# Will this change to a Trainium2 kernel pass its check?

The kernel runs 3 model parts in a row (dcn, ernie, nllbd) on the 8 cores of one Trainium2 chip. It is written with Tile and Bass and kept as a source tree under src/, which a build step joins into one file. The check builds it, runs it in the instruction-level simulator with the race detector on, and compares the outputs with a reference. The source before the change passes.

## The change

~~~diff
--- a/src/plan.py
+++ b/src/plan.py
@@ -14,8 +14,10 @@
     ("end", 182, 182),
 ]
 NORMS = [
-    ("ernie.x1.b", 102, 134), ("ernie.x1.c", 131, 157), ("ernie.out.b", 154, 169), ("ernie.out.c", 166, 185),
-    ("end.fill", 182, 182),
+    ("ernie.x1.b", 102, 134), ("ernie.x1.c", 131, 157),
+]
+ENDS = [
+    ("ernie.out.b", 154, 169), ("ernie.out.c", 166, 185), ("end.fill", 182, 182),
 ]
 ATTENTION = [
     ("ernie.attn.e", 73, 86), ("ernie.attn.b", 83, 99), ("ernie.o.b", 96, 109), ("ernie.attn.c", 106, 130),
@@ -25,7 +27,7 @@
     ("ernie.qkv.e", 63, 76), ("ernie.qkv.b", 73, 86), ("ernie.qkv.c", 83, 109), ("nllbd.ckv", 106, 123),
     ("ernie.up.b", 120, 148), ("ernie.down.b", 145, 157), ("ernie.up.c", 154, 163), ("ernie.down.c", 160, 182),
 ]
-STAGES = [Stage(*s, chain) for chain, stages in enumerate((LONG, NORMS, ATTENTION, LIGHT)) for s in stages]
+STAGES = [Stage(*s, chain) for chain, stages in enumerate((LONG, NORMS, ENDS, ATTENTION, LIGHT)) for s in stages]
 FIRST, LAST = "dcn.in", "end"
 GROUPS = [*dcn.GROUPS, *ernie.GROUPS, *nllbd.GROUPS]
 LANDING = "dcn.in"
--- a/src/schedule.py
+++ b/src/schedule.py
@@ -131,25 +131,28 @@
     yield from columns.add(kit, ps, name, kit.sb("nllbd.x")[:])
     yield from columns.gather(kit, name)
 def chains(kit) -> list[Chain]:
-    every = (norm_chain(kit, kit.ring(5, 1)), long_chain(kit), attention_chain(kit, kit.ring(0, 3)), light_chain(kit, kit.ring(3, 2)))
+    some, attends, light = kit.ring(5, 1), kit.ring(0, 3), kit.ring(3, 2)
+    every = (norm_chain(kit, some), long_chain(kit), end_chain(kit, some), attention_chain(kit, attends), light_chain(kit, light))
     return [Chain(rank, groups) for rank, groups in enumerate(every)]
+def in_warm_bank(kit, name: str, groups):
+    kit.warm_bank_taken = True
+    yield from kit.stage(name, groups)
+    kit.warm_bank_taken = False
 def norm_chain(kit, ring):
+    for c in (B, C):
+        yield from kit.net.landed(f"ernie.osum.in.{c.name}")
+        yield from in_warm_bank(kit, f"ernie.x1.{c.name}", oproj.norm(kit, ring, c))
+def end_chain(kit, ring):
     landed = kit.net.landed
-    def stage(name: str, groups):
-        kit.warm_bank_taken = True
-        yield from kit.stage(name, groups)
-        kit.warm_bank_taken = False
-    for c in (B, C):
-        yield from landed(f"ernie.osum.in.{c.name}")
-        yield from stage(f"ernie.x1.{c.name}", oproj.norm(kit, ring, c))
+    yield AFTER, "ernie.x1.c"
     yield from landed("ernie.part.in.b")
-    yield from stage("ernie.out.b", ernie_leave.run(kit, ring, B))
+    yield from in_warm_bank(kit, "ernie.out.b", ernie_leave.run(kit, ring, B))
     for name in ("out1.e", "out1.b"):
         yield POOL, 0.1
         kit.outputs[name].send()
         kit.outputs[name].own()
     yield from landed("ernie.part.in.c")
-    yield from stage("ernie.out.c", ernie_leave.run(kit, ring, C))
+    yield from in_warm_bank(kit, "ernie.out.c", ernie_leave.run(kit, ring, C))
     yield POOL, 0.1
     kit.outputs["out1.c"].send()
     kit.outputs["out1.c"].own()
~~~

## Review

The diff splits the norm chain into a norm chain and an end chain that share one ring of banks and the warm_bank_taken flag. What do the stage windows and the chain numbers in src/plan.py decide about memory and order?

~~~text
$ cat -n src/plan.py | sed -n '1,80p'
1	from dataclasses import replace
2	from src.common import consts
3	from src.common.arena import Stage
4	from src.dcn import plan as dcn
5	from src.ernie import plan as ernie
6	from src.nllbd import plan as nllbd
7	LONG = [
8	    ("dcn.in", 0, 8), ("dcn.c0", 8, 13), ("dcn.d1", 12, 22), ("dcn.d2", 21, 36), ("dcn.c1", 25, 36),
9	    ("dcn.d3", 35, 40), ("dcn.c2", 39, 52), ("ernie.norm", 51, 63), ("nllbd.mem", 60, 66), ("ernie.qkv.a", 63, 72),
10	    ("ernie.attn.a", 69, 75), ("ernie.o.a", 72, 78), ("ernie.x1.a", 75, 87), ("ernie.up.a", 84, 97),
11	    ("ernie.down.a", 94, 99), ("ernie.out.a", 96, 106), ("nllbd.in", 103, 121), ("nllbd.qkv", 118, 124),
12	    ("nllbd.attn", 121, 129), ("nllbd.o", 126, 135), ("nllbd.cq", 132, 147), ("nllbd.cattn", 144, 154),
13	    ("nllbd.co", 151, 161), ("nllbd.up", 158, 176), ("nllbd.down", 173, 179), ("nllbd.out", 176, 182),
14	    ("end", 182, 182),
15	]
16	NORMS = [
17	    ("ernie.x1.b", 102, 134), ("ernie.x1.c", 131, 157), ("ernie.out.b", 154, 169), ("ernie.out.c", 166, 185),
18	    ("end.fill", 182, 182),
19	]
20	ATTENTION = [
21	    ("ernie.attn.e", 73, 86), ("ernie.attn.b", 83, 99), ("ernie.o.b", 96, 109), ("ernie.attn.c", 106, 130),
22	    ("ernie.o.c", 127, 182),
23	]
24	LIGHT = [
25	    ("ernie.qkv.e", 63, 76), ("ernie.qkv.b", 73, 86), ("ernie.qkv.c", 83, 109), ("nllbd.ckv", 106, 123),
26	    ("ernie.up.b", 120, 148), ("ernie.down.b", 145, 157), ("ernie.up.c", 154, 163), ("ernie.down.c", 160, 182),
27	]
28	STAGES = [Stage(*s, chain) for chain, stages in enumerate((LONG, NORMS, ATTENTION, LIGHT)) for s in stages]
29	FIRST, LAST = "dcn.in", "end"
30	GROUPS = [*dcn.GROUPS, *ernie.GROUPS, *nllbd.GROUPS]
31	LANDING = "dcn.in"
32	LANDINGS = [s.name for s in (*dcn.landings(LANDING), *ernie.landings(LANDING), *nllbd.landings(LANDING))]
33	def slots():
34	    shared = [*consts.slots(FIRST, LAST, "ernie.qkv.c", "ernie.norm"), *(slot for group in GROUPS for slot in group.slots())]
35	    return shared + dcn.slots() + dcn.landings(LANDING) + ernie.slots() + ernie.landings(LANDING) + nllbd.slots() + nllbd.landings(LANDING)
36	def loads():
37	    d, e, n = dcn.loads(), ernie.loads(), nllbd.loads()
38	    held = lambda event, *groups: [replace(load, after=event) for group in groups for load in group]
39	    return [
40	        *d["c0"], *d["cols"],
41	        *held("dcn.x", d["d1"][:1]), *d["d1"][1:], *d["d2"][:1], *d["c1"], *d["two"], *d["d2"][1:], *d["d3"], *d["rows"][:1], *d["c2"], *d["rows"][1:],
42	        *e["cols"], *e["rope"], *n["vectors"][:1], *n["vectors"][2:], *e["heads"], *n["memory"],
43	        *held("ernie.hT.all.a", e["out"], n["vectors"][1:2], e["up"], e["down"]),
44	        *held("ernie.h2T.all.a", n["narrow"], n["out"]),
45	        *held("nllbd.in", n["mlp"]),
46	    ]
~~~

The windows are ernie.x1.c at 131-157 and ernie.out.b at 154-169, and a stage now takes chain 2 for ernie.out.b, ernie.out.c and end.fill. Where does src/schedule.py start and merge the chains?

~~~text
$ cat -n src/schedule.py | sed -n '1,80p'
1	from src import plan
2	from src.common import consts, exchange, outputs
3	from src.common.dims import D, SHARE
4	from src.common.kit import Kit
5	from src.common.mm import warm
6	from src.common.vectors import Vectors
7	from src.common.model import PE, POOL
8	from src.common.norms import root
9	from src.common.weave import AFTER, Chain, weave
10	from src.dcn import cross, deep, pairs, tail
11	from src.dcn import enter as dcn_enter
12	from src.ernie import attention, mlp, oproj, qkv, rope
13	from src.ernie import enter as ernie_enter
14	from src.ernie import leave as ernie_leave
15	from src.ernie.config import A, B, C, QUERIES
16	from src.nllbd import attend, columns, memory, narrow
17	from src.nllbd import enter as nllbd_enter
18	from src.nllbd import leave as nllbd_leave
19	from src.nllbd import mlp as nllbd_mlp
20	OUTPUTS = {"out0": (4, SHARE), "out1.a": (1, SHARE // 2), "out1.e": (1, SHARE // 2), "out1.b": (1, SHARE), "out1.c": (1, SHARE)}
21	EXCHANGES = {
22	    "ernie.hT.all.a": 8.0, "ernie.osum.in.a": 6.0, "ernie.h2T.all.a": 5.2, "ernie.part.in.a": 5.2,
23	    "nllbd.in": 5.5, "nllbd.part.in.o": 4.8, "nllbd.x.all.o": 4.8, "nllbd.part.in.co": 4.8, "nllbd.x.all.co": 4.8,
24	    "nllbd.part.in.down": 4.4,
25	}
26	LATE = {"ernie.part.in.b": 8.0, "ernie.part.in.c": 6.5}
27	def run(tc, ins, outs) -> None:
28	    with tc.sbuf_pool(name="sbuf", bufs=1) as sbuf, tc.psum_pool(name="psum", bufs=1) as psum, tc.manual_schedule():
29	        kit = Kit(tc, ins, outs, sbuf, psum, plan.STAGES, plan.slots(), plan.loads())
30	        kit.vec = Vectors(kit, plan.GROUPS)
31	        landings = {name: kit.sb(name)[:] for name in plan.LANDINGS}
32	        landings |= {name: outputs.landing(kit, name, *sizes) for name, sizes in OUTPUTS.items()}
33	        with exchange.opened(kit, landings) as kit.net:
34	            dcn(kit)
35	            kit.exchanges, kit.late, kit.outputs = EXCHANGES, LATE, make_outputs(kit)
36	            weave(kit, chains(kit))
37	            kit.enter("end.fill")
38	            kit.outputs["out1.c"].finish(fence=True)
39	            nllbd_leave.finish(kit)
40	        kit.enter("end")
41	        print("LOG", kit.model.free[PE], [(n, round(t, 1)) for n, t in kit.log])
42	def make_outputs(kit) -> dict:
43	    y0, ya, yb, yc = (kit.sb(name) for name in ("dcn.y", "ernie.y.a", "ernie.y.b", "ernie.y.c"))
44	    half, out = SHARE // 2, lambda name, *args, **more: outputs.Output(kit, name, *args, **more)
45	    every = [
46	        out("out0", y0[:], 0, 0, blocks=4, pieces=4),
47	        out("out1.a", ya[:], 1, 0, part=(1, 2)),
48	        out("out1.e", yb[:half, :], 1, 0, part=(0, 2)),
49	        out("out1.b", yb[half:, :], 1, 1),
50	        out("out1.c", yc[:], 1, 2),
51	    ]
52	    return {o.name: o for o in every}
53	def dcn(kit) -> None:
54	    consts.make(kit)
55	    dcn_enter.load(kit)
56	    kit.enter("dcn.in")
57	    warm(kit, 60)
58	    turns = kit.ring(2, 4)
59	    dcn_enter.turned(kit, turns, 0)
60	    kit.enter("dcn.c0")
61	    tiles = cross.start(kit, kit.ring(0, 2))
62	    dcn_enter.turned(kit, turns, 1)
63	    dcn_enter.own_channels(kit)
64	    kit.vec.turn("dcn.cols", kit.ring(6, 1))
65	    cross.run(kit, 0, tiles)
66	    kit.enter("dcn.d1")
67	    deep.first(kit, kit.ring(2, 4))
68	    kit.net.swapped("dcn.x1T.other", "dcn.h1T.other.0", "dcn.h1T.other.1")
69	    kit.enter("dcn.d2")
70	    sums = deep.start_second(kit, kit.ring(2, 2))
71	    kit.enter("dcn.c1")
72	    cross.run(kit, 1, pairs.banks(kit.ring(0, 2), 4))
73	    deep.second(kit, sums)
74	    kit.enter("dcn.d3")
75	    sums = deep.last(kit, kit.ring(4, 4))
76	    kit.net.swapped("dcn.x2T.other", "dcn.sum.in")
77	    kit.enter("dcn.c2")
78	    root(kit, kit.sb("fence")[:1, 1:2], 1)
79	    tail.cross(kit, kit.ring(0, 4))
80	    tail.total(kit, sums)
~~~

The windows in src/plan.py were shown, but not yet the code that runs the chains. What do the remaining lines of src/schedule.py show of the chains, their waits and their order?

~~~text
$ cat -n src/schedule.py | sed -n '81,160p'
81	    tail.norm(kit)
82	    rope.double(kit)
83	    warm(kit, 40)
84	    kit.vec.turn("ernie.cols", kit.ring(3, 1))
85	    kit.model.reset()
86	    tail.finish(kit, sums)
87	def long_chain(kit):
88	    high, stage, landed = kit.ring(6, 2), kit.stage, kit.net.landed
89	    y0, y1a = kit.outputs["out0"], kit.outputs["out1.a"]
90	    kit.hooks = {
91	        "ernie.hT.all.a": [lambda: ernie_enter.gather(kit, 1)],
92	        "ernie.osum.in.a": [lambda: ernie_enter.gather(kit, 2)],
93	        "ernie.h2T.all.a": [lambda: y0.send(2)],
94	        "nllbd.in": [lambda: y0.send(1)],
95	        "nllbd.x.all.o": [y0.send, y1a.send, y1a.own, y0.finish, y1a.finish],
96	    }
97	    yield from stage("ernie.norm", ernie_enter.run(kit, kit.ring(0, 4)))
98	    yield from rope.tables(kit, kit.ring(2, 2))
99	    yield PE, 0.2
100	    kit.vec.turn("nllbd.turned", kit.ring(7, 1))
101	    yield from stage("nllbd.mem", memory.turned(kit, kit.ring(0, 2)))
102	    yield from stage("ernie.qkv.a", qkv.run(kit, high, QUERIES["a"]))
103	    yield from stage("ernie.attn.a", attention.attend(kit, "a", (0,), high, high, high))
104	    yield from stage("ernie.o.a", oproj.run(kit, high, A))
105	    yield from stage("ernie.x1.a", oproj.norm(kit, high, A))
106	    yield PE, 0.2
107	    kit.vec.turn("nllbd.norms", high)
108	    yield from stage("ernie.up.a", mlp.up(kit, high, A))
109	    yield from stage("ernie.down.a", mlp.down(kit, high, A))
110	    y0.own()
111	    yield from stage("ernie.out.a", ernie_leave.run(kit, high, A))
112	    yield from stage("nllbd.in", nllbd_enter.send(kit))
113	    halves, stats = yield from nllbd_enter.begin(kit)
114	    yield from narrow.norm(kit, high, halves, stats, "a")
115	    yield from columns.start(kit)
116	    yield from stage("nllbd.qkv", narrow.qkv(kit, high))
117	    yield from stage("nllbd.attn", attend.own(kit, high))
118	    yield from stage("nllbd.o", residual(kit, high, "o"))
119	    yield from stage("nllbd.cq", narrow.norm(kit, high, *columns.gathered(kit, "o"), "c"))
120	    yield from narrow.cross_q(kit, high)
121	    yield AFTER, "nllbd.ckv"
122	    yield from stage("nllbd.cattn", attend.cross(kit, high))
123	    yield from stage("nllbd.co", residual(kit, high, "co"))
124	    yield from stage("nllbd.up", narrow.norm(kit, high, *columns.gathered(kit, "co"), "m"))
125	    yield from nllbd_mlp.up(kit, high)
126	    yield from stage("nllbd.down", nllbd_mlp.down(kit, high))
127	    ps = yield from columns.bias(kit, high, "down")
128	    yield from stage("nllbd.out", nllbd_leave.run(kit, ps))
129	def residual(kit, ring, name: str):
130	    ps = yield from columns.bias(kit, ring, name)
131	    yield from columns.add(kit, ps, name, kit.sb("nllbd.x")[:])
132	    yield from columns.gather(kit, name)
133	def chains(kit) -> list[Chain]:
134	    every = (norm_chain(kit, kit.ring(5, 1)), long_chain(kit), attention_chain(kit, kit.ring(0, 3)), light_chain(kit, kit.ring(3, 2)))
135	    return [Chain(rank, groups) for rank, groups in enumerate(every)]
136	def norm_chain(kit, ring):
137	    landed = kit.net.landed
138	    def stage(name: str, groups):
139	        kit.warm_bank_taken = True
140	        yield from kit.stage(name, groups)
141	        kit.warm_bank_taken = False
142	    for c in (B, C):
143	        yield from landed(f"ernie.osum.in.{c.name}")
144	        yield from stage(f"ernie.x1.{c.name}", oproj.norm(kit, ring, c))
145	    yield from landed("ernie.part.in.b")
146	    yield from stage("ernie.out.b", ernie_leave.run(kit, ring, B))
147	    for name in ("out1.e", "out1.b"):
148	        yield POOL, 0.1
149	        kit.outputs[name].send()
150	        kit.outputs[name].own()
151	    yield from landed("ernie.part.in.c")
152	    yield from stage("ernie.out.c", ernie_leave.run(kit, ring, C))
153	    yield POOL, 0.1
154	    kit.outputs["out1.c"].send()
155	    kit.outputs["out1.c"].own()
156	    yield AFTER, "nllbd.part.in.down.sent"
157	    for name in ("out1.e", "out1.b"):
158	        kit.outputs[name].finish(fence=True)
159	def attention_chain(kit, ring):
160	    stage = kit.stage
~~~

Lines 136-158 ran the two x1 stages and the two out stages strictly in turn. src/schedule.py imports AFTER, Chain and weave from src/common/weave.py, and the new line yields AFTER with ernie.x1.c. How does the weave choose between chains, and what event satisfies that AFTER?

~~~text
$ cat -n src/common/weave.py | sed -n '1,80p'
1	from src.common.mm import DUMMY, warm
2	from src.common.model import BAR, FAST, PE, is_ap
3	AFTER = "after"
4	PATIENCE = 0.3
5	ENOUGH = 1.25
6	DEMAND = 2000.0
7	DELAY = 0.25
8	SAME = 0.12
9	def straight(groups):
10	    while True:
11	        try:
12	            next(groups)
13	        except StopIteration as end:
14	            return end.value
15	class Chain:
16	    def __init__(self, rank: int, groups):
17	        self.rank, self.groups, self.done, self.group = rank, groups, False, None
18	    def trace(self) -> None:
19	        self.group = next(self.groups, None)
20	        self.done = self.group is None
21	    def start(self, model, flags: set) -> float:
22	        engine, *rest = self.group
23	        if engine == AFTER:
24	            return 0.0 if rest[0] in flags else float("inf")
25	        return max([model.free[engine]] + [model.when_written(x) if is_ap(x) else x.when_free(model) for x in rest[1:]])
26	def weave(kit, chains: list[Chain]) -> None:
27	    model = kit.model
28	    for chain in chains:
29	        chain.trace()
30	    while any(not c.done for c in chains):
31	        waiting = [(c.start(model, kit.flags), c.rank, c) for c in chains if not c.done]
32	        start, rank, chain = min(waiting, key=lambda w: w[:2])
33	        assert start < float("inf"), [(c.rank, c.group) for c in chains]
34	        engine, *rest = chain.group
35	        if engine != AFTER:
36	            for other_start, other_rank, other in waiting:
37	                patience = min(PATIENCE, rest[0]) if other.group[0] == engine else SAME
38	                if other_rank < rank and other.group[0] != AFTER and other_start < start + patience:
39	                    start, chain = other_start, other
40	                    break
41	            model.now = start
42	            if chain.group[0] == PE:
43	                top_up(kit, start)
44	        chain.trace()
45	def top_up(kit, start: float) -> None:
46	    model = kit.model
47	    missing = ENOUGH * BAR - model.work(start)
48	    if missing > 0 and model.work(start, real=True) > DEMAND and not kit.warm_bank_taken:
49	        room = start - model.free[PE] + DELAY
50	        warm(kit, int(min(room / (DUMMY * FAST), missing / DUMMY + 1)))
~~~

src/plan.py builds Stage from src/common/arena.py with a chain number. The change puts three stages in a chain of their own and raises the numbers of the ATTENTION and LIGHT stages by one. How does the arena use windows and chain numbers to place slots?

~~~text
$ cat -n src/common/arena.py | sed -n '1,80p'
1	from dataclasses import dataclass
2	from src.common.dims import BANK, BANKS, P, size_of
3	ALIGN = 32
4	MARGINS = ((16.0, 20.0), (12.0, 15.0), (8.0, 15.0), (5.0, 12.0), (1.0, 10.0))
5	@dataclass(frozen=True)
6	class Stage:
7	    name: str
8	    start: float
9	    end: float
10	    chain: int = 0
11	@dataclass(frozen=True)
12	class Slot:
13	    name: str
14	    shape: tuple
15	    dtype: object
16	    born: str
17	    dies: str
18	    copies: int = 1
19	    @property
20	    def stride(self) -> int:
21	        n = size_of(self.dtype)
22	        for d in self.shape[1:]:
23	            n *= d
24	        return -(-n // ALIGN) * ALIGN
25	    @property
26	    def nbytes(self) -> int:
27	        return self.stride * self.copies
28	def place(slots: list[Slot], stages: list[Stage], margins=MARGINS[-1]) -> tuple[dict[str, int], int]:
29	    near, far = margins
30	    at = {s.name: (i, s) for i, s in enumerate(stages)}
31	    life = {}
32	    for s in slots:
33	        (a, born), (b, dies) = at[s.born], at[s.dies]
34	        assert s.name not in life and born.start <= dies.end, s.name
35	        life[s.name] = (a, born, b, dies)
36	    def before(x, y) -> bool:
37	        (_, _, end, dies), (start, born, _, _) = x, y
38	        if dies.chain == born.chain:
39	            return end < start and dies.end + near <= born.start
40	        return dies.end + far <= born.start
41	    def apart(x, y) -> bool:
42	        return before(x, y) or before(y, x)
43	    done: list[tuple[int, int, tuple]] = []
44	    offsets = {}
45	    for slot in sorted(slots, key=lambda s: (-s.nbytes, life[s.name][0], life[s.name][2])):
46	        mine = life[slot.name]
47	        busy = sorted((lo, hi) for lo, hi, other in done if not apart(mine, other))
48	        start = 0
49	        for lo, hi in busy:
50	            if start + slot.nbytes <= lo:
51	                break
52	            start = max(start, hi)
53	        offsets[slot.name] = start
54	        done.append((start, start + slot.nbytes, mine))
55	    return offsets, max(hi for _, hi, _ in done)
56	class Ring:
57	    def __init__(self, arena: "Arena", first: int, count: int, more: tuple = ()):
58	        assert first + count <= BANKS
59	        self.arena, self.banks, self.count, self.turn = arena, [*range(first, first + count), *more], count + len(more), 0
60	    def next(self, shape, dtype, name: str = "ps"):
61	        nbytes = size_of(dtype)
62	        for d in shape[1:]:
63	            nbytes *= d
64	        wide = -(-nbytes // BANK)
65	        if self.turn % self.count + wide > self.count:
66	            self.turn = 0
67	        bank = self.banks[self.turn % self.count]
68	        self.turn = (self.turn + wide) % self.count
69	        return self.arena.bank(bank, shape, dtype, name)
70	class Arena:
71	    def __init__(self, sbuf, psum, slots: list[Slot], stages: list[Stage], limit: int):
72	        self.sbuf, self.psum = sbuf, psum
73	        self.slots = {s.name: s for s in slots}
74	        for margins in MARGINS:
75	            self.offsets, self.total = place(slots, stages, margins)
76	            if self.total <= limit:
77	                break
78	        assert self.total <= limit, f"the plan takes {self.total} bytes of a partition, {limit} are there"
79	        self.tiles: dict[tuple[str, int], object] = {}
80	        self.bank_of: dict[str, int] = {}
~~~

The place function compares a slot dying in ernie.x1.c (end 157) with one born in ernie.out.c (start 166): under one chain a near margin up to 8 lets them share bytes, under two chains far margin 10 to 20 forbids it. src/schedule.py calls ring, stage and enter on the Kit of src/common/kit.py. What state do they keep per stage, and what do they signal at a stage's end?

~~~text
$ cat -n src/common/kit.py | sed -n '1,80p'
1	from src.common.arena import Arena
2	from src.common.model import Model, Timed
3	from src.common.pipeline import Pipeline
4	from src.common.stream import Stream
5	SBUF_LIMIT = 207 * 1024
6	def whole(tensor):
7	    return tensor[tuple(slice(None) for _ in tensor.shape)]
8	class Kit:
9	    def __init__(self, tc, ins, outs, sbuf, psum, stages, slots, loads):
10	        self.model = Model()
11	        self.tc, self.nc = tc, Timed(tc.nc, self.model)
12	        self.ins = {name: whole(t) for name, t in ins.items()}
13	        self.outs = [whole(t) for t in outs]
14	        self.stages = {s.name for s in stages}
15	        self.entered: set[str] = set()
16	        self.arena = Arena(sbuf, psum, slots, stages, SBUF_LIMIT)
17	        self.model.bank_of = self.arena.bank_of
18	        self.warm_bank_taken = False
19	        self.flags: set[str] = set()
20	        self.stream, self.pipeline = Stream(self, loads), Pipeline(self)
21	        self.sb, self.ring = self.arena.sb, self.arena.ring
22	        self.exchanges: dict[str, float] = {}
23	        self.late: dict[str, float] = {}
24	        self.hooks: dict[str, list] = {}
25	        self.log: list[tuple[str, float]] = []
26	        self.rank = self.tc.nc.sync.partition_id()
27	        self.parity = self.rank % 2
28	        self.rank_dve = self.tc.nc.vector.partition_id()
29	        self.parity_dve = self.rank_dve % 2
30	        self.net = None
31	        self.vec = None
32	    def enter(self, stage: str) -> None:
33	        assert stage in self.stages, stage
34	        self.entered.add(stage)
35	        self.log.append((stage, self.model.now))
36	        self.stream.pump()
37	    def stage(self, name: str, groups):
38	        self.enter(name)
39	        yield from groups
40	        self.flags.add(name)
41	        self.log.append((name + ".end", self.model.now))
42	    def born(self, slot: str) -> bool:
43	        return self.arena.slots[slot].born in self.entered
44	    def event(self, name: str, inst=None) -> None:
45	        self.stream.event(name, inst)
~~~

The landed waits and the opened network come from src/common/exchange.py. Which semaphores and queues does it use, and does the order of landed calls across chains carry a count?

~~~text
$ cat -n src/common/exchange.py | sed -n '1,80p'
1	from contextlib import contextmanager
2	from concourse import mybir
3	from concourse.libnrt import get_dma_mask_from_physical
4	from concourse.replica_groups import PhysicalAddress, logical_to_physical_core_id
5	from src.common.dims import CORES, GROUPS
6	from src.common.model import POOL
7	from src.common.weave import AFTER
8	ARM = mybir.EngineType.Pool
9	FIXED, RATE = 4.5, 0.14e6
10	ALL_ENGINES = 16
11	def address(arm, rank: int):
12	    logical = arm.logical - arm.logical % CORES + rank
13	    return PhysicalAddress.from_phys(logical_to_physical_core_id(logical, arm.node_id_4), node_id=arm.node_id_4)
14	def target(arm, rank: int) -> dict:
15	    pa = address(arm, rank)
16	    return {"pid": pa.pnc, "routing_id": pa.rid, "dma_engine_mask": get_dma_mask_from_physical(arm.pa.phys, pa.phys)}
17	def incoming(arm, rank: int) -> int:
18	    return get_dma_mask_from_physical(address(arm, rank).phys, arm.pa.phys).bit_count()
19	class Exchange:
20	    def __init__(self, kit, cc, landings: dict):
21	        self.kit, self.cc, self.landings = kit, cc, landings
22	        self.sem = dict(zip(landings, cc.sems, strict=True))
23	        self.rings_free, self.swaps = 0.0, {}
24	        self.last = None
25	    def _touch(self, name: str) -> None:
26	        some = self.landings[name]
27	        while len(some.shape) > 2:
28	            some = some[:, 0]
29	        readers, self.kit.model.readers = self.kit.model.readers, {}
30	        self.kit.nc.gpsimd.tensor_copy(out=self.kit.sb("fence")[:1, :1], in_=some[:1, :1])
31	        self.kit.model.readers = readers
32	    def _read(self, name: str, inst) -> None:
33	        kit = self.kit
34	        self.last = None if self.last == name else self.last
35	        kit.event(name, inst)
36	        if name in kit.hooks:
37	            fence = kit.nc.gpsimd.memset(kit.sb("fence")[:], 0.0)
38	            sync = mybir.DependencyInfo(mybir.DependencyClass.Sync, mybir.DependencyReason.DATA)
39	            kit.tc.add_manual_dep(fence.ins, inst.ins.name, sync, reason="sends behind a landed exchange")
40	            kit.model.free[POOL] = max(kit.model.free[POOL], kit.model.last[1] + 0.2)
41	            for send in kit.hooks[name]:
42	                send()
43	    def _broadcast(self, name: str, src, **form) -> None:
44	        if name not in self.kit.exchanges and self.last:
45	            self._touch(self.last)
46	            self.last = None
47	        model, out, sem = self.kit.model, self.landings[name], self.sem[name]
48	        inc = self.cc.remote_dma_broadcast_einops(out, src, remote_sem=sem, **form)
49	        self.cc.wait_inc(sem, inc, acquire=[out])
50	        start = max(model.free[POOL], model.when_written(src))
51	        model.free[POOL] = start + 0.05
52	        nbytes = out.nbytes() / RATE
53	        if name in self.kit.exchanges:
54	            arrival = start + self.kit.exchanges[name] + 0.5 * max(0.0, self.rings_free - start)
55	        else:
56	            arrival = max(start, self.rings_free) + self.kit.late.get(name, nbytes + FIXED)
57	        self.rings_free = max(start, self.rings_free) + nbytes
58	        model.arrives(out, arrival)
59	        self.kit.flags.add(f"{name}.sent")
60	        if name in self.kit.exchanges:
61	            model.readers[out.tensor.name] = lambda inst: self._read(name, inst)
62	            self.last = name
63	    def gather(self, name: str, src, pattern: str, sizes=None) -> None:
64	        self._broadcast(name, src, repeat=pattern, sizes=sizes)
65	    def scatter(self, name: str, src, pattern: str, sizes=None) -> None:
66	        self._broadcast(name, src, rearrange=pattern, sizes=sizes)
67	    def landed(self, name: str):
68	        if f"{name}.sent" not in self.kit.flags:
69	            yield AFTER, f"{name}.sent"
70	    def swap_pairs(self, swaps: dict) -> None:
71	        for arm in self.kit.tc.SwitchCoreId([ARM]):
72	            for name, pieces in swaps.items():
73	                for piece, src in pieces:
74	                    self.cc.remote_dma(piece(self.landings[name]), src, remote_sem=self.sem[name], **target(arm, arm.logical % CORES ^ 1))
75	        self.swaps |= swaps
76	    def swapped(self, *names: str) -> None:
77	        for name in names:
78	            self.cc.wait_inc(self.sem[name], ALL_ENGINES * len(self.swaps[name]), acquire=[self.landings[name]])
79	    def to_first(self, name: str, piece, src) -> None:
80	        sem = self.sem[name]
~~~

The chain number matters for slots born or dying in ernie.x1.c, ernie.out.b, ernie.out.c or end.fill. src/plan.py takes the ernie slots from src/ernie/plan.py. Which slots die at ernie.x1.c and are born at ernie.out.c, with what sizes?

~~~text
$ cat -n src/ernie/plan.py | sed -n '1,80p'
1	from src.common.arena import Slot
2	from src.common.dims import BF16, CORES, D, F32, HALF, KD, P, SHARE
3	from src.common.stream import blocks
4	from src.common.vectors import Group
5	from src.ernie import rope
6	from src.ernie.config import A, BLOCKS, C, CHUNKS, HEADS, HIDDEN, MINE, PARTS, QUERIES, TOKENS
7	GROUPS = [Group("ernie.cols", {"ernie_g_a": D, "ernie_g_m": D}, "dcn.in", "dcn.c2", "ernie.x1.c")]
8	KH = HIDDEN // P
9	WIDE = SHARE * CORES
10	def query_slots(q) -> list[Slot]:
11	    at = lambda name: f"ernie.{name}.{q.name}"
12	    n = WIDE if q.keys else CORES * q.share
13	    return [
14	        Slot(at("raw"), (P, n), BF16, at("qkv"), at("qkv"), copies=3),
15	        Slot(at("rope"), (P, n), BF16, at("qkv"), at("qkv"), copies=4),
16	        *([Slot(at("vT"), (P, n), BF16, at("qkv"), at("qkv"))] if q.keys else []),
17	    ]
18	def attention_slots(name: str, keys: int) -> list[Slot]:
19	    at = lambda part: f"ernie.{part}.{name}"
20	    return [
21	        Slot(at("p"), (P, 1, keys * P), BF16, at("attn"), at("attn"), copies=3),
22	        Slot(at("pT"), (P, keys, HEADS, P), BF16, at("attn"), at("attn"), copies=2),
23	        Slot(at("sm"), (P, 3, 1), F32, at("attn"), at("attn"), copies=4),
24	    ]
25	def chunk_slots(c) -> list[Slot]:
26	    at = lambda name: f"ernie.{name}.{c.name}"
27	    first_mix = {"a": "ernie.attn.a", "b": "ernie.attn.e", "c": "ernie.attn.c"}[c.name]
28	    return [
29	        Slot(at("mix"), (P, HEADS, CORES, c.share), BF16, first_mix, at("o")),
30	        Slot(at("osum"), (P, CORES, KD, c.share), BF16, at("o"), at("x1")),
31	        Slot(at("x1T"), (P, KD, c.share), F32, at("x1"), at("out")),
32	        Slot(at("x1g"), (P, KD, c.share), F32, at("x1"), at("x1")),
33	        Slot(at("sq"), (P, KD, c.share), BF16, at("x1"), at("x1")),
34	        Slot(at("ms"), (c.share, 1), F32, at("x1"), at("x1")),
35	        Slot(at("diag"), (c.share, c.share), F32, at("x1"), at("x1")),
36	        Slot(at("h2T"), (P, KD, c.share), BF16, at("x1"), at("up")),
37	        Slot(at("th"), (P, c.tokens), F32, at("up"), at("up"), copies=2),
38	        Slot(at("act"), (P, c.tokens), F32, at("up"), at("up"), copies=2),
39	        Slot(at("hidT"), (P, KH, c.tokens), BF16, at("up"), at("down")),
40	        Slot(at("part"), (P, CORES, KD, c.share), BF16, at("down"), at("out")),
41	        Slot(at("yT"), (P, KD, c.share), BF16, at("out"), at("out")),
42	        Slot(at("y"), (c.share, D), BF16, at("out"), "end" if c is A else "end.fill"),
43	    ]
44	def landings(born: str) -> list[Slot]:
45	    out = [Slot(f"ernie.hT.all.{name}", (P, CORES, KD, SHARE), BF16, born, f"ernie.qkv.{last}") for name, last in zip("abc", "ebc")]
46	    for c in CHUNKS:
47	        at = lambda name: f"ernie.{name}.{c.name}"
48	        out += [
49	            Slot(at("osum.in"), (P, CORES, KD, c.share), BF16, born, at("x1")),
50	            Slot(at("h2T.all"), (P, CORES, KD, c.share), BF16, born, at("up")),
51	            Slot(at("part.in"), (P, CORES, KD, c.share), BF16, born, at("out")),
52	        ]
53	    return out
54	def slots() -> list[Slot]:
55	    qkv, attn = "ernie.qkv.c", "ernie.attn.c"
56	    out = [slot for q in QUERIES.values() for slot in query_slots(q)] + [slot for c in CHUNKS for slot in chunk_slots(c)]
57	    out += [slot for name, keys in (("a", 2), ("e", 2), ("b", 4), ("c", BLOCKS)) for slot in attention_slots(name, keys)]
58	    return out + [
59	        *(Slot(f"ernie.hT.{name}", (P, KD, SHARE), BF16, "ernie.norm", "ernie.attn.a") for name in "abc"[:PARTS]),
60	        Slot("ernie.wq", (P, KD, HEADS * P), BF16, "dcn.in", qkv),
61	        Slot("ernie.wk", (P, KD, P), BF16, "dcn.in", qkv),
62	        Slot("ernie.wv", (P, KD, P), BF16, "dcn.in", qkv),
63	        Slot("ernie.wo", (P, HEADS, D), BF16, "dcn.c2", f"ernie.o.{C.name}"),
64	        Slot("ernie.wg", (P, KD, HIDDEN), BF16, "ernie.norm", f"ernie.up.{C.name}"),
65	        Slot("ernie.wu", (P, KD, HIDDEN), BF16, "ernie.norm", f"ernie.up.{C.name}"),
66	        Slot("ernie.wd", (P, KH, D), BF16, "dcn.c2", f"ernie.down.{C.name}"),
67	        Slot("ernie.cs", (P, 2, BLOCKS, 64), BF16, "dcn.in", "ernie.norm"),
68	        Slot("ernie.cs2", (P, 2, BLOCKS, 64, 2), BF16, "dcn.c2", "ernie.norm"),
69	        Slot("ernie.cosT", (P, TOKENS), BF16, "ernie.norm", qkv),
70	        Slot("ernie.sinT", (P, TOKENS), BF16, "ernie.norm", qkv),
71	        Slot("ernie.y0T", (P, KD, MINE), BF16, "ernie.norm", f"ernie.x1.{C.name}"),
72	        Slot("ernie.y0g", (P, KD, MINE), F32, "ernie.norm", "ernie.norm"),
73	        Slot("ernie.junk", (P, HALF), BF16, "dcn.c2", "dcn.c2", copies=2),
74	        Slot("ernie.ss", (P, 2), F32, "dcn.c2", "ernie.norm"),
75	        Slot("ernie.diag", (P, MINE), F32, "ernie.norm", "ernie.norm"),
76	        Slot("ernie.qT", (P, HEADS, TOKENS), BF16, "ernie.qkv.a", attn),
77	        Slot("ernie.kT", (P, TOKENS), BF16, "ernie.qkv.a", attn),
78	        Slot("ernie.v", (P, BLOCKS, P), BF16, "ernie.qkv.a", attn),
79	    ]
80	def loads():
~~~

The slot shapes depend on c.share, KD, D and CORES, which src/ernie/config.py and src/common/dims.py set. What are the chunk sizes of chunks a, b and c?

~~~text
$ cat -n src/ernie/config.py | sed -n '1,60p'
1	from dataclasses import dataclass
2	from src.common.dims import CORES, P, SHARE
3	PARTS = 3
4	MINE = PARTS * SHARE
5	TOKENS = CORES * MINE
6	BLOCKS = TOKENS // P
7	HEADS = 2
8	DIM = 128
9	HIDDEN = 384
10	EPS = 1e-6
11	SCALE = 0.088388348
12	@dataclass(frozen=True)
13	class Chunk:
14	    name: str
15	    start: int
16	    share: int
17	    @property
18	    def mine(self) -> slice:
19	        return slice(self.start, self.start + self.share)
20	    @property
21	    def cols(self) -> slice:
22	        return slice(CORES * self.start, CORES * (self.start + self.share))
23	    @property
24	    def tokens(self) -> int:
25	        return CORES * self.share
26	A, B, C = Chunk("a", 0, 16), Chunk("b", 16, 48), Chunk("c", 64, 32)
27	CHUNKS = (A, B, C)
28	@dataclass(frozen=True)
29	class Queries:
30	    name: str
31	    part: int
32	    start: int
33	    share: int
34	    keys: bool
35	    @property
36	    def cols(self) -> slice:
37	        first = CORES * (SHARE * self.part + self.start)
38	        return slice(first, first + CORES * self.share)
39	QUERIES = {q.name: q for q in (Queries("a", 0, 0, 16, True), Queries("e", 0, 16, 16, False), Queries("b", 1, 0, 32, True), Queries("c", 2, 0, 32, True))}
40	def keys_of(block: int) -> int:
41	    return max(2, block + 1)
42	def home(block: int):
43	    if block < 2:
44	        return (A, B)[block], slice(0, CORES), slice(0, SHARE // 2)
45	    half = CORES // 2
46	    cores = slice(0, half) if block % 2 == 0 else slice(half, CORES)
47	    return (B, cores, slice(16, 48)) if block < 4 else (C, cores, slice(0, 32))
~~~

The slot sizes of a chunk need the constants CORES, KD, D and P. What are they in src/common/dims.py?

~~~text
$ cat -n src/common/dims.py | sed -n '1,60p'
1	from concourse import mybir
2	P = 128
3	CORES = 8
4	GROUPS = [list(range(CORES))]
5	SHARE = 32
6	WIDE_BLOCK = CORES * SHARE
7	D = 1024
8	KD = D // P
9	BANK = 2048
10	BANKS = 8
11	HALF = 512
12	BF16 = mybir.dt.bfloat16
13	F32 = mybir.dt.float32
14	ACT = mybir.ActivationFunctionType
15	ALU = mybir.AluOpType
16	AXIS = mybir.AxisListType
17	ALL_AXES = ("core_a", "core_b", "hbm")
18	def size_of(dtype) -> int:
19	    return mybir.dt.size(dtype)
20	def spans(total: int, step: int) -> list[tuple[int, int]]:
21	    return [(a, min(step, total - a)) for a in range(0, total, step)]
~~~

With c.share 32 and D 1024, y of chunk c takes 2048 bytes and yT of chunk c 8 x 32 x 2 = 512. Only slots of at most 2048 bytes are placed with or after y of chunk c. The ring on bank 5 is shared by the two chains, and weave.py, which imports warm from src/common/mm.py, guards it with warm_bank_taken. Which bank does warm write?

~~~text
$ cat -n src/common/mm.py | sed -n '1,60p'
1	from src.common.dims import F32, P
2	from src.common.model import FAST, LEAST, PE, Emptied
3	WARM_BANK, DUMMY = 5, 128
4	def busy(count: int, columns: int) -> float:
5	    return count * max(LEAST, columns * FAST)
6	def accumulate(nc, out, pairs, first: bool = True, last: bool = True):
7	    done, pairs = [], list(pairs)
8	    for i, (lhsT, rhs) in enumerate(pairs):
9	        done.append(nc.tensor.matmul(out, lhsT=lhsT, rhs=rhs, start=first and i == 0, stop=last and i == len(pairs) - 1))
10	    return done[0]
11	def in_units(nc, ps, out, pairs, columns: int, unit: float = 0.42, first: bool = True, last: bool = True):
12	    pairs = list(pairs)
13	    step = max(1, round(unit / busy(1, columns)))
14	    for a in range(0, len(pairs), step):
15	        part = pairs[a : a + step]
16	        yield PE, busy(len(part), columns), *([Emptied(ps)] if a == 0 and first else []), part[0][1], part[-1][1], part[0][0]
17	        accumulate(nc, out, part, first and a == 0, last and a + step >= len(pairs))
18	def turn(kit, ps, src, rows: int) -> None:
19	    kit.nc.tensor.transpose(out=ps, in_=src, identity=kit.sb("ident")[:rows, :rows])
20	def token_major(kit, ps, lhsT, k_tiles: int, weight, rows=()):
21	    nc, ones = kit.nc, kit.sb("ones")
22	    tokens = ps.shape[0]
23	    pairs = [(ones[:1, :tokens], row) for row in rows] + [(lhsT(k), weight(k)) for k in range(k_tiles)]
24	    return accumulate(nc, ps, pairs)
25	def warm(kit, count: int = 1) -> None:
26	    if count > 0:
27	        some = kit.sb("warm")
28	        ps = kit.arena.bank(WARM_BANK, (P, DUMMY), F32, "ps_warm")
29	        kit.model.for_nobody = True
30	        accumulate(kit.nc, ps[:], [(some[:, :P], some[:, :DUMMY])] * count)
31	        kit.model.for_nobody = False
~~~

WARM_BANK is 5. The margin step and the emitted order of the new rank are open. Does the changed kernel pass?

## Verdict

1. The change moves ernie.out.b and ernie.out.c to a separate weave chain with rank 2, behind the long chain, and gives them and end.fill chain 2 in src/plan.py; ring(5, 1) and warm_bank_taken stay shared.
2. Before, one generator ran x1.b, x1.c, out.b and out.c in turn (schedule.py 142-152). Now AFTER ernie.x1.c does it: kit.py 37-41 sets that flag after the last group of x1.c, and the next statement clears warm_bank_taken in the same step. So bank 5 and the flag keep their order; warm (mm.py 28) stays excluded.
3. The part landings still wait for their sent flags (exchange.py 67-69); each output has its own semaphore (line 22), with sends before finish.
4. Memory: arena.py 36-40 now applies far instead of near to slots dying in x1.c (157) and born in out.c (166). Far is at least 10 and 157 + 10 > 166, so these slots cannot share bytes; the rule is stricter. The flattened stage order is the same. y.c (32 x 1024, BF16) takes 2048 bytes, so larger slots keep their offsets at an equal margin. Slots dying in out.b or out.c leave no bytes for a later stage short of the end.
5. The risk that weighs most is a small slot moved by that rule, or an emission order against the windows. The lower rank likely delays the out stages. The exact layout and the margin were not computed, so they stay open but weigh little.

Forecast: passes.

## The check

~~~text
tile_stack_dcn_ernie_nllbd.py: 43 modules, 2016 lines
Relative error of output 0 in the simulator: 3.301e-03
Relative error of output 1 in the simulator: 4.540e-03
Relative error of output 2 in the simulator: 5.673e-03
1 passed
~~~

## What the pass rests on

The changed kernel passed with relative errors of 3.301e-03, 4.540e-03 and 5.673e-03. Which stage times does the log of this run print for ernie.x1.c, ernie.down.b and ernie.out.b, which decide whether the AFTER wait orders anything?

~~~text
$ grep -rnE LOG check.log
(not printed)
~~~

The log is not printed. Does ernie.x1.c end before or after ernie.down.b ends, whose scatter sets the flag of the landed wait?

~~~text
$ cat -n check.log | sed -n '6,8p'
7	Worker: 1, cores: [0]
8	Worker: 2, cores: [1]
~~~

The print holds no line 6, so it does not show when ernie.x1.c ends against ernie.down.b. Does when_written in src/common/model.py, which weave.py line 25 calls, return a time for a landing that nothing has sent?

~~~text
$ grep -rnE 'def when_written|def arrives|self\.written|_written|inf|def when_free|ready' src/common/model.py
19:    def when_free(self, model) -> float:
29:        self.written: dict[str, list] = {}
50:    def when_written(self, ap) -> float:
51:        return self._last(self.written, self._where(ap))
58:    def arrives(self, ap, time: float) -> None:
59:        self.put(self.written, self._where(ap), time, "")
67:            start = max(start, self._last(self.written, place, engine))
69:            start = max(start, self._last(self.written, place, engine), self._last(self.read, place, engine))
77:            self.put(self.written, place, end, engine)
~~~

A wait that can be dropped without harm would prove nothing, so what an unsent landing does matters. Which default do the lines around when_written and arrives in src/common/model.py give for a tensor with no entry?

~~~text
$ cat -n src/common/model.py | sed -n '15,94p'
15	    return n
16	class Emptied:
17	    def __init__(self, tile):
18	        self.tile = tile[:]
19	    def when_free(self, model) -> float:
20	        return model.when_read(self.tile)
21	class Model:
22	    def __init__(self):
23	        self.bank_of: dict[str, int] = {}
24	        self.for_nobody = False
25	        self.readers: dict = {}
26	        self.reset()
27	    def reset(self) -> None:
28	        self.free = dict.fromkeys(ENGINES, 0.0)
29	        self.written: dict[str, list] = {}
30	        self.read: dict[str, list] = {}
31	        self.matmuls = [(-WINDOW, 0.0, 2 * BAR, False)]
32	        self.now = 0.0
33	        self.last = (0.0, 0.0)
34	    def _where(self, ap) -> tuple[str, int, int]:
35	        name, size, (pitch, _), *dims = ap.tensor.name, size_of(ap.dtype), *ap.ap
36	        if isinstance(ap.offset, int):
37	            lo = ap.offset % pitch if pitch else ap.offset
38	            hi = lo + sum(step * (count - 1) for step, count in dims) + 1
39	        else:
40	            lo, hi = 0, pitch
41	        if name in self.bank_of:
42	            base = self.bank_of[name] * BANK
43	            return "psum", base + lo * size, base + hi * size
44	        return name, lo * size, hi * size
45	    @staticmethod
46	    def _last(table: dict, place, engine: str = "") -> float:
47	        key, lo, hi = place
48	        times = [t + (SYNC if who != engine else 0.0) for a, b, t, who in table.get(key, ()) if a < hi and lo < b]
49	        return max(times, default=0.0)
50	    def when_written(self, ap) -> float:
51	        return self._last(self.written, self._where(ap))
52	    def when_read(self, ap) -> float:
53	        return self._last(self.read, self._where(ap))
54	    def put(self, table: dict, place, time: float, engine: str) -> None:
55	        key, lo, hi = place
56	        rest = [x for x in table.get(key, ()) if not (lo <= x[0] and x[1] <= hi and x[2] <= time)]
57	        table[key] = [*rest, (lo, hi, time, engine)]
58	    def arrives(self, ap, time: float) -> None:
59	        self.put(self.written, self._where(ap), time, "")
60	    def run(self, engine: str, took: float, outs: list, ins: list, columns_: tuple = ()) -> None:
61	        ins, outs = [self._where(x) for x in ins], [self._where(x) for x in outs]
62	        start = self.free[engine]
63	        banks = {("psum", lo // BANK * BANK, -(-hi // BANK) * BANK) for key, lo, hi in (*ins, *outs) if key == "psum"}
64	        for place in banks:
65	            start = max(start, self._last(self.read, place, engine))
66	        for place in ins:
67	            start = max(start, self._last(self.written, place, engine))
68	        for place in outs:
69	            start = max(start, self._last(self.written, place, engine), self._last(self.read, place, engine))
70	        if engine == PE:
71	            took = self._matmul(start, took, *columns_)
72	        end = self.free[engine] = start + took
73	        self.last = (start, end)
74	        for place in ins:
75	            self.put(self.read, place, end, engine)
76	        for place in outs:
77	            self.put(self.written, place, end, engine)
78	    def work(self, until: float, real: bool = False) -> float:
79	        since = until - WINDOW
80	        these = [m for m in self.matmuls if m[1] > since and m[0] < until and not (real and m[3])]
81	        return sum(n * (min(end, until) - max(start, since)) / (end - start) for start, end, n, _ in these)
82	    def _matmul(self, start: float, passes: float, n: int, rows: int) -> float:
83	        self.matmuls = [m for m in self.matmuls if m[1] > start - WINDOW]
84	        took = passes * max(LEAST, n * (FAST if self.work(start) >= BAR else SLOW))
85	        self.matmuls.append((start, start + took, n * rows / 128, self.for_nobody))
86	        return took
87	def took(engine: str, name: str, kwargs: dict, out) -> float:
88	    source = next((kwargs[k] for k in ("in_", "in0") if is_ap(kwargs.get(k))), out)
89	    sources = [kwargs[k] for k in ("in_", "in0", "in1") if is_ap(kwargs.get(k))]
90	    n = columns(source) if name in ("tensor_reduce", "bn_stats") else columns(out)
91	    if engine == POOL:
92	        return 0.55 if name == "tensor_tensor" else 0.15
93	    psum = any("PSUM" in str(s.space).upper() for s in sources)
94	    narrow = all(size_of(s.dtype) == 2 for s in sources)
~~~

Line 49 of src/common/model.py gives 0.0 to a tensor with no entry, so an unsent landing does not hold a group back. x1.c likely ends before down.b, which leaves the landed wait decisive. What happens to the read of ernie.part.in.b when end_chain does not wait for it?

The landed wait for ernie.part.in.b in end_chain holds ernie.out.b back until the light chain has emitted the scatter of part.b. Lines 46-49 of src/common/model.py give an unsent landing the time 0.0, so without this wait the weave can emit the PE reads as soon as ernie.x1.c ends, likely some microseconds before the scatter, with no arrival to wait for. The first matmuls should then read SBUF bytes of the landing that nothing has written.

~~~diff
--- a/src/schedule.py
+++ b/src/schedule.py
@@ -145,7 +145,6 @@
 def end_chain(kit, ring):
     landed = kit.net.landed
     yield AFTER, "ernie.x1.c"
-    yield from landed("ernie.part.in.b")
     yield from in_warm_bank(kit, "ernie.out.b", ernie_leave.run(kit, ring, B))
     for name in ("out1.e", "out1.b"):
         yield POOL, 0.1
~~~

Bad read: the simulator likely stops at a PE matmul of ernie.out.b that reads uninitialized bytes of ernie.part.in.b; a refusal of the build at the unwritten tile is less likely.

~~~text
tile_stack_dcn_ernie_nllbd.py: 43 modules, 2015 lines
E   concourse.bass_interp.WorkerFailure: Worker process crashed during simulation: 1 (exit code 1), 2 (exit code 1), 3 (exit code 1), 4 (exit code 1), 6 (exit code 1), 7 (exit code 1), 8 (exit code 1)
E   Worker 1 raised RuntimeError: Attempt to read data for sbuf tensor ernie_part_in_b_0_119 (id: 19) accessed memory that's uninitialized [len(self.mem_ids) = 246]
E   caused by RuntimeError: in instruction I-9025: OpDebugInfo(OpDebugInfoData { op_name: None, tensorizer_id: None, filename: Some("tile_stack_dcn_ernie_nllbd.py"), lineno: Some(236), bass_funcname: Some("common_model__Engine.__getattr__.<locals>.timed"), kernel_name: Some("test_tile_stack_dcn_ernie_nllbd:timed_kernel"), 
E   (The other workers' errors are in this exception's `raised`, and on stderr.)
1 failed
~~~

## Why

In src/schedule.py, end_chain keeps the landed wait for ernie.part.in.b, so ernie.out.b is emitted only after _broadcast in src/common/exchange.py has issued the scatter and its wait_inc and set the sent flag. It also yields AFTER "ernie.x1.c", a flag that Kit.stage adds once that stage's groups are done, so the two chains use ring(5, 1) and warm_bank_taken in turn. The changed kernel passed. With the landed wait removed and the AFTER kept, worker 1 stopped at a read of uninitialized memory in ernie_part_in_b_0_119. This bears out the landed wait; no run isolates the AFTER wait, the rank of 2 or the stricter sharing rule in src/common/arena.py. To carry away: with ernie.out.b behind ernie.x1.c and its landed wait, the kernel passed; without that wait, the changed kernel failed.

Read before the verdict: src/plan.py:1-80, src/schedule.py:1-80, src/schedule.py:81-160, src/common/weave.py:1-80, src/common/arena.py:1-80, src/common/kit.py:1-80, src/common/exchange.py:1-80, src/ernie/plan.py:1-80, src/ernie/config.py:1-60, src/common/dims.py:1-60, src/common/mm.py:1-60.
